# Will this change to a Trainium2 kernel pass its check?

The kernel runs 4 model parts in a row (aimv2, gmlpb, mamba370, rnnt) on the 8 cores of one Trainium2 chip. It is written with Tile and Bass and kept as a source tree under src/, which a build step joins into one file. The check builds it, runs it in the instruction-level simulator with the race detector on, and compares the outputs with a reference. The source before the change passes.

## The change

~~~diff
--- a/src/aimv2/attend.py
+++ b/src/aimv2/attend.py
@@ -54,10 +54,13 @@
         k, s, nc, b = self.k, self.s, self.k.nc, block(t)
         s.need(nc.tensor, f"C{t}_0", f"C{t}_1", "EV0", "EV1", "EV2")
         at = 128 * t - BLOCKS[b][0]
-        if at == 0:
+        if at == 0 and b < 2:
             s.take(nc.tensor, SUMS, f"PD{b}")
+            self.sums = k.bank[SUMS]
+        elif at == 0:
+            self.sums = self.take(f"P{t}", f"PD{b}")
         for r in range(TILES):
-            last = nc.tensor.matmul(k.bank[SUMS][:, at:at + 128], k["v"][:, r, :], k[f"pT{t % NT}"][:, r, :], start=r == 0, stop=r == TILES - 1)
+            last = nc.tensor.matmul(self.sums[:, at:at + 128], k["v"][:, r, :], k[f"pT{t % NT}"][:, r, :], start=r == 0, stop=r == TILES - 1)
         s.mark(f"P{t}", k.pe, last)
     def close(self, b):
         k, s, nc, (c0, n) = self.k, self.s, self.k.nc, BLOCKS[b]
@@ -84,7 +87,7 @@
         s.need(nc.vector, f"P{(BLOCKS[b][0] + BLOCKS[b][1]) // 128 - 1}", f"CN{b}")
         for blk, lo, cols, name, core, cores, off, w in CLASSES:
             if blk == b:
-                out, cells = k[name][:, core:core + cores, off:off + w], [t[:, lo:lo + cols] for t in (k.bank[SUMS], k["rb"])]
+                out, cells = k[name][:, core:core + cores, off:off + w], [t[:, lo:lo + cols] for t in (k.bank[SUMS] if b < 2 else self.sums, k["rb"])]
                 if w == A:
                     out, cells = out.rearrange("p c (i j) -> p c i j", i=STEPS), [t.rearrange("p (i c j) -> p c i j", i=STEPS, c=CORES) for t in cells]
                 else:
--- a/src/aimv2/attention.py
+++ b/src/aimv2/attention.py
@@ -8,16 +8,17 @@
 from src.common.lanes import Steps
 from src.common.pe import warm
 from src.common.section import behind, finished, section
-from src.gmlpb import offset
 from src.gmlpb.position import Turn, permute
 WEIGHTS = {1: "k", 2: "q", 3: "v"}
 FRONT = ("SQ0", "SQ1", "RT0", "SC0", "RT1", "T0", "SC1", "T1", "D0", "SQ2", "Wk", "D1", "RT2", "SC2", "k0a", "SQ3", "T2", "Wq", "RT3", "Ek0a",
          "D2", "q0a", "SC3", "SQ5", "T3", "Eq0a", "SQ4", "D3", "RT4", "SQ6", "SC4", "k0b", "SC5", "Ek0b", "T4", "SQ7", "q0b", "SQ8", "D4", "T5",
          "Eq0b", "RT6", "SC6", "D5", "SC7", "T6", "V0", "D6", "SQ9", "T7", "V1", "RT8", "D7", "SC8", "V2", "SC9", "T8", "D8", "V3", "T9", "k1", "D9",
          "Ek1", "EV0", "M0_0", "R0_0", "k2", "Ek2", "M0_1", "R0_1", "M0_2", "R0_2", "G0", "M1_0", "R1_0", "M1_1", "R1_1")
-BEHIND = {0: ("V4", "V5"), 1: ("V6", "V7", "EV1", "q1", "Eq1"), 2: ("V8", "V9", "EV2"), 5: ("CP0",), 6: ("q2", "Eq2"), 9: ("CP1",)}
-ACT_FIRST = {6: ("CN0",), 10: ("CN1",)}
-DVE_EARLY = {5: ("CL0",), 7: ("PD0",), 9: ("CL1",), 11: ("PD1",)}
+BEHIND = {0: ("q1",), 1: ("V4", "V5", "V6", "V7"), 2: ("V8", "V9"), 5: ("q2",), 6: ("CP0",), 10: ("CP1",)}
+ACT_FIRST = {7: ("CN0",)}
+ACT_AMONG = {1: ("Eq1",), 2: ("EV1",), 3: ("EV2",), 6: ("Eq2",)}
+DVE_EARLY = {7: ("PD0",)}
+DVE_LAST = {5: ("CL0",), 9: ("CL1",)}
 def frames():
     out = []
     for f in range(TILES + 1):
@@ -27,7 +28,7 @@
             out += [f"{step}{f}_{j}" for j in range(2) for step in "MR"]
         out += DVE_EARLY.get(f, ())
         if before:
-            out.append(f"X{f - 1}_0")
+            out += [f"X{f - 1}_0", *ACT_AMONG.get(f, ())]
         if last:
             out += [f"T{f - 2}_0", f"C{f - 2}_0", f"T{f - 2}_1"]
         if before:
@@ -36,10 +37,11 @@
             out.append(f"C{f - 2}_1")
         if here and f:
             out += [f"M{f}_2", f"R{f}_2", f"G{f}"]
+        out += DVE_LAST.get(f, ())
         if f >= 3:
             out.append(f"P{f - 3}")
         out += BEHIND.get(f, ())
-    return out + ["CL2", "T9_0", "C9_0", "T9_1", "C9_1", "PD1", "P8", "CP2", "CN2", "P9", "PD2"]
+    return out + ["CN1", "CL2", "T9_0", "C9_0", "T9_1", "C9_1", "PD1", "P8", "CP2", "CN2", "P9", "PD2"]
 def attention(k):
     nc = k.nc
     with section(k, "aimv2_attention"):
@@ -67,7 +69,7 @@
         heads.scale("v", w["v"], nc.gpsimd, k.pool)
         steps = {"SQ": norm.square, "RT": norm.root, "SC": norm.scale, "D": norm.drain, "V": heads.values, "EV": heads.values_out,
                  "M": attend.scores, "R": attend.reduce, "G": attend.gather, "X": attend.weights, "T": norm.turn, "C": attend.copy, "P": attend.product,
-                 "CL": attend.close, "CP": attend.spread, "CN": attend.spread_out, "PD": attend.place, "WS": lambda t: offset.row_sum(k, s, t)}
+                 "CL": attend.close, "CP": attend.spread, "CN": attend.spread_out, "PD": attend.place}
         def run(names):
             for name in names:
                 if name in ("Wk", "Wq"):
@@ -100,20 +102,16 @@
         vector_lane.hold(nc.tensor, rows)
         spread = vectors.spread_out(k, banks[4], vectors.spread(k, banks[4]))
         turn.tiles(banks[0:4], 4)
-        run([f"WS{t}" for t in (4, 5, 6, 7, 0, 1, 2, 3)])
         s.need(nc.gpsimd, "V9", "q2")
         permute(k, range(4))
-        for h in range(2):
-            k.stream.release(f"wp{h}", k.pool, k.pool.n if h == 0 else permuted, also=[s.at[f"WS{4 * h + 3}"]])
-        k.stream.issue("gu5")
+        left = k.pool.n
         vector_lane.hold(nc.gpsimd, rows)
-        diagonal = offset.diagonal(k, s)
         turned = [turn.copy(nc.vector, k.dve) for _ in range(4)]
         k.act.hold(nc.tensor, spread)
         s.need(nc.tensor, "PD1", "PD2")
         columns = vectors.turn(k, k.bank[5:7])
         warm(k, k.bank[7], 5)
-        finished(k, ["wsum", "wdiag", "prow"], (k.pool, diagonal))
+        finished(k, ["wp0", "wp1", "prow"], (k.pool, left), (vector_lane, rows))
         finished(k, "wposT", turned[-1])
         finished(k, "send1a", s.at["PD1"])
         finished(k, "send1b", s.at["PD2"])
--- a/src/aimv2/dense.py
+++ b/src/aimv2/dense.py
@@ -3,6 +3,7 @@
 from src.aimv2.project import Own
 from src.common import vectors
 from src.common.dims import ACT, GELU, LN_EXP, SILU
+from src.common.lanes import Steps
 from src.common.section import behind as ending, finished, section
 from src.gmlpb import dense_in, offset
 from src.gmlpb.loads import constants
@@ -14,6 +15,12 @@
     nc = k.nc
     with section(k, "aimv2_dense"):
         own, turn = Own(k), Turn(k)
+        sums = Steps(k)
+        for h in (1, 0):
+            for c in range(4):
+                offset.row_sum(k, sums, 4 * h + c)
+            k.stream.release(f"wp{h}", *sums.at[f"WS{4 * h + 3}"])
+        diagonal = offset.diagonal(k, sums)
         k.stream.issue("wzv")
         rows = constants(k, k.io[0])
         own.last_sums()
@@ -54,6 +61,7 @@
         seconds = [k.bank[b] for b in (5, 7, 0)]
         dense_in.open_second(k, seconds)
         places = [k.bank[b] for b in (1, 2, 3, 6)]
+        k.pool.hold(nc.tensor, diagonal)
         counts += [offset.product(k, i, places[i]) for i in range(3)]
         ready = dense_in.norm_in(k, [(lambda i=i, p=p: first_out(k, 0, *p, counts[i]), p[1]) for i, p in enumerate(pieces)], k.bank[4])
         nc.scalar.preload_act_table_set(GELU)
~~~

## Review

The diff moves the row sums WS and the diagonal from src/aimv2/attention.py to src/aimv2/dense.py, reorders the frames and takes a bank by self.take for block 2. Starting from the hunks in src/aimv2/attention.py: what do FRONT, the frame tables and the steps table look like before the change?

~~~text
$ cat -n src/aimv2/attention.py | sed -n '1,80p'
1	from src.aimv2.attend import Attend
2	from src.aimv2.config import TILES
3	from src.aimv2.loads import gain, own_rows, qkv_weight, x_tile
4	from src.aimv2.norm import Norm
5	from src.aimv2.qkv import Heads
6	from src.common import consts, vectors
7	from src.common.dims import LN_EXP
8	from src.common.lanes import Steps
9	from src.common.pe import warm
10	from src.common.section import behind, finished, section
11	from src.gmlpb import offset
12	from src.gmlpb.position import Turn, permute
13	WEIGHTS = {1: "k", 2: "q", 3: "v"}
14	FRONT = ("SQ0", "SQ1", "RT0", "SC0", "RT1", "T0", "SC1", "T1", "D0", "SQ2", "Wk", "D1", "RT2", "SC2", "k0a", "SQ3", "T2", "Wq", "RT3", "Ek0a",
15	         "D2", "q0a", "SC3", "SQ5", "T3", "Eq0a", "SQ4", "D3", "RT4", "SQ6", "SC4", "k0b", "SC5", "Ek0b", "T4", "SQ7", "q0b", "SQ8", "D4", "T5",
16	         "Eq0b", "RT6", "SC6", "D5", "SC7", "T6", "V0", "D6", "SQ9", "T7", "V1", "RT8", "D7", "SC8", "V2", "SC9", "T8", "D8", "V3", "T9", "k1", "D9",
17	         "Ek1", "EV0", "M0_0", "R0_0", "k2", "Ek2", "M0_1", "R0_1", "M0_2", "R0_2", "G0", "M1_0", "R1_0", "M1_1", "R1_1")
18	BEHIND = {0: ("V4", "V5"), 1: ("V6", "V7", "EV1", "q1", "Eq1"), 2: ("V8", "V9", "EV2"), 5: ("CP0",), 6: ("q2", "Eq2"), 9: ("CP1",)}
19	ACT_FIRST = {6: ("CN0",), 10: ("CN1",)}
20	DVE_EARLY = {5: ("CL0",), 7: ("PD0",), 9: ("CL1",), 11: ("PD1",)}
21	def frames():
22	    out = []
23	    for f in range(TILES + 1):
24	        here, before, last = f < TILES, f >= 1, f >= 2
25	        out += ACT_FIRST.get(f, ())
26	        if here and f > 1:
27	            out += [f"{step}{f}_{j}" for j in range(2) for step in "MR"]
28	        out += DVE_EARLY.get(f, ())
29	        if before:
30	            out.append(f"X{f - 1}_0")
31	        if last:
32	            out += [f"T{f - 2}_0", f"C{f - 2}_0", f"T{f - 2}_1"]
33	        if before:
34	            out += [f"X{f - 1}_1", f"X{f - 1}_2"]
35	        if last:
36	            out.append(f"C{f - 2}_1")
37	        if here and f:
38	            out += [f"M{f}_2", f"R{f}_2", f"G{f}"]
39	        if f >= 3:
40	            out.append(f"P{f - 3}")
41	        out += BEHIND.get(f, ())
42	    return out + ["CL2", "T9_0", "C9_0", "T9_1", "C9_1", "PD1", "P8", "CP2", "CN2", "P9", "PD2"]
43	def attention(k):
44	    nc = k.nc
45	    with section(k, "aimv2_attention"):
46	        s = Steps(k)
47	        norm, attend = Norm(k, s), Attend(k, s, range(5))
48	        heads = Heads(k, s)
49	        nc.scalar.preload_act_table_set(LN_EXP)
50	        ready = consts.first(k)
51	        ga, w, own_lane, vector_lane = k.io[TILES], dict(zip("kqv", k.io[TILES + 1:TILES + 4])), k.io[TILES + 4], k.io[TILES + 5]
52	        for i in range(TILES):
53	            x_tile(k, i)
54	            if i == 0:
55	                gain(k, ga)
56	            if i in WEIGHTS:
57	                qkv_weight(k, WEIGHTS[i], w[WEIGHTS[i]])
58	        k.stream.issue("wo0")
59	        k.core = nc.sync.partition_id()
60	        k.stream.issue("gate4")
61	        k.pool.hold(nc.tensor, ready)
62	        k.pool.hold(nc.scalar, ready)
63	        k.pool.hold(nc.vector, ready)
64	        warm(k, k.bank[7], 8)
65	        ga.hold(nc.gpsimd)
66	        s.mark("ga", k.pool, nc.gpsimd.tensor_copy(k["ga"][:], k["garows"][:]))
67	        heads.scale("v", w["v"], nc.gpsimd, k.pool)
68	        steps = {"SQ": norm.square, "RT": norm.root, "SC": norm.scale, "D": norm.drain, "V": heads.values, "EV": heads.values_out,
69	                 "M": attend.scores, "R": attend.reduce, "G": attend.gather, "X": attend.weights, "T": norm.turn, "C": attend.copy, "P": attend.product,
70	                 "CL": attend.close, "CP": attend.spread, "CN": attend.spread_out, "PD": attend.place, "WS": lambda t: offset.row_sum(k, s, t)}
71	        def run(names):
72	            for name in names:
73	                if name in ("Wk", "Wq"):
74	                    heads.scale(name[1], w[name[1]], nc.vector, k.dve)
75	                elif name[0] in "kq":
76	                    heads.project(name)
77	                elif name[0:2] in ("Ek", "Eq"):
78	                    heads.project_out(name[1:])
79	                else:
80	                    kind = name.rstrip("0123456789_")
~~~

Lines 1 to 80 hold FRONT, the old frame tables and the steps table, but not the banks and finished calls. The hunk in src/aimv2/attend.py gives product a slot from self.take. How do take, product, close and spread claim banks and wait?

~~~text
$ cat -n src/aimv2/attend.py | sed -n '1,80p'
1	from src.aimv2.config import BLOCKS, CLASSES, TILES
2	from src.aimv2.plan import NP, NT
3	from src.aimv2.qkv import chunk
4	from src.common.dims import A, ACT, ALU, AX, BF16, CORES, STEPS
5	TURNED, SUMS = (5, 6), 7
6	HALVES = (0, 4, TILES)
7	def block(t):
8	    return next(b for b, (c0, n) in enumerate(BLOCKS) if c0 <= 128 * t < c0 + n)
9	class Attend:
10	    def __init__(self, k, s, banks):
11	        self.k, self.s, self.banks, self.turn, self.bank = k, s, banks, 0, {}
12	    def take(self, name, reader):
13	        b = self.bank[name] = self.banks[self.turn % len(self.banks)]
14	        self.turn += 1
15	        self.s.take(self.k.nc.tensor, b, reader)
16	        return self.k.bank[b]
17	    def scores(self, t, j):
18	        k, s, nc, (c0, n) = self.k, self.s, self.k.nc, BLOCKS[j]
19	        s.need(nc.tensor, chunk("q", t), *sorted({chunk("k", r) for r in range(c0 // 128, (c0 + n) // 128)}))
20	        bank = self.take(f"M{t}_{j}", f"X{t}_{j}")
21	        s.mark(f"M{t}_{j}", k.pe, nc.tensor.matmul(bank[:, 0:n], k["qT"][:, 128 * t:128 * t + 128], k["kT"][:, c0:c0 + n], start=True, stop=True))
22	    def reduce(self, t, j):
23	        k, s, n = self.k, self.s, BLOCKS[j][1]
24	        s.need(k.nc.vector, f"M{t}_{j}")
25	        s.mark(f"R{t}_{j}", k.dve, k.nc.vector.tensor_reduce(k["mx"][:, t, j:j + 1], k.bank[self.bank[f"M{t}_{j}"]][:, 0:n], AX.X, ALU.max, negate=True))
26	    def gather(self, t):
27	        k, s, mx = self.k, self.s, self.k["mx"]
28	        s.need(k.nc.vector, *[f"R{t}_{j}" for j in range(3)])
29	        s.mark(f"G{t}", k.dve, k.nc.vector.scalar_tensor_tensor(k["nm"][:, t:t + 1], mx[:, t, 0:1], mx[:, t, 1:2], mx[:, t, 2:3], ALU.min, ALU.min))
30	    def weights(self, t, j):
31	        k, s, nc, (c0, n) = self.k, self.s, self.k.nc, BLOCKS[j]
32	        s.need(nc.scalar, f"G{t}")
33	        if j == 0:
34	            s.take(nc.scalar, f"p{t % NP}", f"T{t}_1")
35	        src = k.bank[self.bank[f"M{t}_{j}"]][:, 0:n]
36	        s.mark(f"X{t}_{j}", k.act, nc.scalar.activation(k[f"p{t % NP}"][:, c0:c0 + n], src, ACT.Exp, bias=k["nm"][:, t:t + 1], accum_out=k["sums"][:, t, j:j + 1]))
37	    def turned(self, t, h):
38	        k, s, nc, bank = self.k, self.s, self.k.nc, TURNED[h]
39	        s.need(nc.tensor, f"X{t}_{2 * h}")
40	        s.take(nc.tensor, bank, f"C{t}_{h}")
41	        ps = k.bank[bank][:].bitcast(BF16)
42	        for i, r in enumerate(range(*HALVES[h:h + 2])):
43	            last = nc.tensor.transpose(ps[:, 128 * i:128 * i + 128], k[f"p{t % NP}"][:, 128 * r:128 * r + 128], k["ident"][:])
44	        s.mark(f"T{t}_{h}", k.pe, last)
45	    def copy(self, t, h):
46	        k, s, nc = self.k, self.s, self.k.nc
47	        engine, lane, copy = (nc.vector, k.dve, nc.vector.tensor_copy) if h else (nc.scalar, k.act, nc.scalar.copy)
48	        s.need(engine, f"T{t}_{h}")
49	        s.take(engine, f"pT{t % NT}_{h}", f"P{t}")
50	        lo, hi = HALVES[h:h + 2]
51	        src = k.bank[TURNED[h]][:].bitcast(BF16)[:, 0:128 * (hi - lo)].rearrange("p (r q) -> p r q", q=128)
52	        s.mark(f"C{t}_{h}", lane, copy(k[f"pT{t % NT}"][:, lo:hi, :], src))
53	    def product(self, t):
54	        k, s, nc, b = self.k, self.s, self.k.nc, block(t)
55	        s.need(nc.tensor, f"C{t}_0", f"C{t}_1", "EV0", "EV1", "EV2")
56	        at = 128 * t - BLOCKS[b][0]
57	        if at == 0:
58	            s.take(nc.tensor, SUMS, f"PD{b}")
59	        for r in range(TILES):
60	            last = nc.tensor.matmul(k.bank[SUMS][:, at:at + 128], k["v"][:, r, :], k[f"pT{t % NT}"][:, r, :], start=r == 0, stop=r == TILES - 1)
61	        s.mark(f"P{t}", k.pe, last)
62	    def close(self, b):
63	        k, s, nc, (c0, n) = self.k, self.s, self.k.nc, BLOCKS[b]
64	        t0, t1 = c0 // 128, (c0 + n) // 128
65	        s.need(nc.vector, *[f"X{t}_{j}" for t in range(t0, t1) for j in range(3)])
66	        k.dve.hold(nc.vector, k.dve(nc.vector.tensor_reduce(k["rinv"][:, t0:t1], k["sums"][:, t0:t1, 0:3], AX.X, ALU.add)))
67	        k.dve.hold(nc.vector, k.dve(nc.vector.reciprocal(k["rinv"][:, t0:t1], k["rinv"][:, t0:t1])))
68	        s.take(nc.vector, "diag", f"CP{b}")
69	        for t in range(t0, t1):
70	            last = nc.vector.tensor_scalar(k["diag"][:, t - t0, :], k["ident"][:], k["rinv"][:, t:t + 1], None, ALU.mult)
71	        s.mark(f"CL{b}", k.dve, last)
72	    def spread(self, b):
73	        k, s, cnt = self.k, self.s, BLOCKS[b][1] // 128
74	        s.need(k.nc.tensor, f"CL{b}")
75	        s.take(k.nc.tensor, TURNED[1], f"CN{b}")
76	        s.mark(f"CP{b}", k.pe, k.nc.tensor.matmul(k.bank[TURNED[1]][:, 0:128 * cnt], k["ones"][:], k["diag"][:, 0:cnt, :], start=True, stop=True))
77	    def spread_out(self, b):
78	        k, s, n = self.k, self.s, BLOCKS[b][1]
79	        s.need(k.nc.scalar, f"CP{b}")
80	        s.take(k.nc.scalar, "rb", f"PD{b}")
~~~

The banks and finished calls of the section, past line 80 of src/aimv2/attention.py, are still open. What does the rest of run, and of the section down to the finished calls, hold and release?

~~~text
$ cat -n src/aimv2/attention.py | sed -n '80,140p'
80	                    kind = name.rstrip("0123456789_")
81	                    at = [int(n) for n in name[len(kind):].split("_")]
82	                    (attend.turned if kind == "T" and len(at) == 2 else steps[kind])(*at)
83	        pid = nc.gpsimd.partition_id()
84	        rows = vectors.load(k, vector_lane, pid)
85	        run(FRONT)
86	        s.need(nc.gpsimd, "SQ7")
87	        k.pool.hold(nc.gpsimd)
88	        consts.rest(k)
89	        k.pool.hold(nc.gpsimd)
90	        permute(k, range(4, 8))
91	        permuted = k.pool.n
92	        s.need(nc.gpsimd, "SC9")
93	        own = own_rows(k, own_lane, pid)
94	        run(frames())
95	        k.pe.hold(nc.sync)
96	        k.stream.issue("up4")
97	        turn, banks = Turn(k), k.bank[0:5]
98	        s.need(nc.tensor, "X9_2", "CN2")
99	        k.pool.hold(nc.tensor, permuted)
100	        vector_lane.hold(nc.tensor, rows)
101	        spread = vectors.spread_out(k, banks[4], vectors.spread(k, banks[4]))
102	        turn.tiles(banks[0:4], 4)
103	        run([f"WS{t}" for t in (4, 5, 6, 7, 0, 1, 2, 3)])
104	        s.need(nc.gpsimd, "V9", "q2")
105	        permute(k, range(4))
106	        for h in range(2):
107	            k.stream.release(f"wp{h}", k.pool, k.pool.n if h == 0 else permuted, also=[s.at[f"WS{4 * h + 3}"]])
108	        k.stream.issue("gu5")
109	        vector_lane.hold(nc.gpsimd, rows)
110	        diagonal = offset.diagonal(k, s)
111	        turned = [turn.copy(nc.vector, k.dve) for _ in range(4)]
112	        k.act.hold(nc.tensor, spread)
113	        s.need(nc.tensor, "PD1", "PD2")
114	        columns = vectors.turn(k, k.bank[5:7])
115	        warm(k, k.bank[7], 5)
116	        finished(k, ["wsum", "wdiag", "prow"], (k.pool, diagonal))
117	        finished(k, "wposT", turned[-1])
118	        finished(k, "send1a", s.at["PD1"])
119	        finished(k, "send1b", s.at["PD2"])
120	        finished(k, ["rows", "cols", "urows", "ucols"], (vector_lane, rows), (k.dve, columns))
121	        finished(k, ["brows", "blhs", "spread", "h0"], (vector_lane, rows), (k.act, spread))
122	        finished(k, ["xo_0", "xo_1"], (own_lane, own))
123	        finished(k, [f"bank{b}" for b in range(8)], (k.pe, k.pe.n), turned[-1], (k.dve, columns), (k.act, spread))
124	        behind(k)
~~~

Attend.take rotates over range(5), line 98 of src/aimv2/attention.py waits for X9_2 and CN2 but not PD2, and then banks[0:4] and banks[4] are written. Hazards: (a) block 2's sums slot overwritten before PD2; (b) lost or cyclic orders in the reordered frames; (c) wp0, wp1, wsum, wdiag freed or read early; (d) gu5 no longer issued there; (e) WS steps and PSUM in src/aimv2/dense.py. How do Steps.take, need and mark work?

~~~text
$ cat -n src/common/lanes.py | sed -n '1,80p'
1	class Lane:
2	    def __init__(self, tc, name):
3	        self.sem, self.n, self.seen = tc.alloc_semaphore(name), 0, {}
4	    def restart(self):
5	        self.n, self.seen = 0, {}
6	    def __call__(self, inst, by=1):
7	        inst.then_inc(self.sem, by)
8	        self.n += by
9	        return self.n
10	    def dma(self, inst):
11	        return self(inst, 16)
12	    def hold(self, engine, count=None):
13	        count = self.n if count is None else count
14	        if count > self.seen.get(engine.engine, 0):
15	            engine.wait_ge(self.sem, count)
16	            self.seen[engine.engine] = count
17	class Ring:
18	    def __init__(self, items):
19	        self.items, self.turn = list(items), -1
20	        self.credit = [None] * len(self.items)
21	    def take(self, *engines):
22	        self.turn += 1
23	        credit = self.credit[self.turn % len(self.items)]
24	        for lane, count in credit or ():
25	            for engine in engines:
26	                lane.hold(engine, count)
27	        return self.items[self.turn % len(self.items)]
28	    def give(self, *credit):
29	        self.credit[self.turn % len(self.items)] = credit
30	class Steps:
31	    def __init__(self, k):
32	        self.k, self.at, self.reader = k, {}, {}
33	    def need(self, engine, *names):
34	        for name in names:
35	            lane, count = self.at[name]
36	            lane.hold(engine, count)
37	    def mark(self, name, lane, inst):
38	        self.at[name] = (lane, lane(inst))
39	    def take(self, engine, buffer, reader):
40	        if buffer in self.reader:
41	            self.need(engine, self.reader[buffer])
42	        self.reader[buffer] = reader
~~~

Hazard (a) depends on which slot the P8 claim gets, so on each earlier step that advances a rotation. The import in src/aimv2/attention.py names src/aimv2/qkv.py as the home of Heads. Which banks do project, project_out, values and values_out claim and wait for?

~~~text
$ cat -n src/aimv2/qkv.py | sed -n '1,75p'
1	from src.aimv2.config import CHUNKS, SCALE, VTILES
2	from src.common.dims import ALU
3	BANK = {"k0a": 2, "q0a": 3, "k0b": 2, "q0b": 3, "k1": 2, "k2": 3, "q1": 5, "q2": 6}
4	VBANK = (4, 6, 7)
5	class Heads:
6	    def __init__(self, k, s):
7	        self.k, self.s = k, s
8	    def scale(self, w, lane, engine, mine):
9	        k, s, t = self.k, self.s, self.k["wqkv"][:, "qkv".index(w)]
10	        lane.hold(engine)
11	        s.need(engine, "ga")
12	        if engine is k.nc.vector:
13	            last = engine.tensor_tensor(t, t, k["garows"][:].unsqueeze(2).to_broadcast([128, 8, 128]), ALU.mult)
14	        else:
15	            for kt in range(8):
16	                last = engine.tensor_scalar(t[:, kt], t[:, kt], k["ga"][:, kt:kt + 1], None, ALU.mult)
17	        s.mark("W" + w, mine, last)
18	    def project(self, name):
19	        k, s, nc, (c0, n) = self.k, self.s, self.k.nc, CHUNKS[name[1:]]
20	        s.need(nc.tensor, "W" + name[0], *[f"D{i}" for i in range(c0 // 128, (c0 + n) // 128)])
21	        s.take(nc.tensor, BANK[name], "E" + name)
22	        for kt in range(8):
23	            last = nc.tensor.matmul(k.bank[BANK[name]][:, 0:n], k["wqkv"][:, "qkv".index(name[0]), kt, :], k["hT"][:, kt, c0:c0 + n], start=kt == 0, stop=kt == 7)
24	        s.mark(name, k.pe, last)
25	    def project_out(self, name):
26	        k, s, nc, (c0, n) = self.k, self.s, self.k.nc, CHUNKS[name[1:]]
27	        s.need(nc.scalar, name)
28	        s.mark("E" + name, k.act, nc.scalar.mul(k[name[0] + "T"][:, c0:c0 + n], k.bank[BANK[name]][:, 0:n], SCALE if name[0] == "q" else 1.0))
29	    def values(self, i):
30	        k, s, nc, g = self.k, self.s, self.k.nc, i // 4
31	        bank, at = k.bank[VBANK[g]], 128 * (i % 4)
32	        s.need(nc.tensor, "Wv", f"D{i}")
33	        if i % 4 == 0:
34	            s.take(nc.tensor, VBANK[g], f"EV{g}")
35	        for kt in range(8):
36	            last = nc.tensor.matmul(bank[:, at:at + 128], k["hT"][:, kt, 128 * i:128 * i + 128], k["wqkv"][:, 2, kt, :], start=kt == 0, stop=kt == 7)
37	        s.mark(f"V{i}", k.pe, last)
38	    def values_out(self, g):
39	        k, s, nc, (r0, cnt) = self.k, self.s, self.k.nc, VTILES[g]
40	        s.need(nc.scalar, f"V{r0 + cnt - 1}")
41	        s.mark(f"EV{g}", k.act, nc.scalar.copy(k["v"][:, r0:r0 + cnt, :], k.bank[VBANK[g]][:, 0:128 * cnt].rearrange("p (r e) -> p r e", e=128)))
42	def chunk(w, tile):
43	    return f"E{w}{next(c for c, (c0, n) in CHUNKS.items() if c0 <= 128 * tile < c0 + n)}"
~~~

Hazards (c) and (e) depend on what row_sum and diagonal read, write and wait for, since the diff now calls them from src/aimv2/dense.py. What do these and offset.product do in src/gmlpb/offset.py?

~~~text
$ cat -n src/gmlpb/offset.py | sed -n '1,70p'
1	from src.common.dims import A, AB, ABC, ACT, ALU, CORES
2	from src.common.vectors import B_S
3	from src.gmlpb.config import parts
4	def row_sum(k, s, t):
5	    nc, name = k.nc, f"wp{t // 4}"
6	    k.stream.ready(nc.scalar, name)
7	    s.take(nc.scalar, "junk", f"WS{t}")
8	    s.mark(f"WS{t}", k.act, nc.scalar.activation(k["junk"][0:ABC, 0:768], k[name][:, t % 4, :], ACT.Copy, accum_out=k["wsum"][:, t:t + 1]))
9	def diagonal(k, s):
10	    g, d, copy = k.nc.gpsimd, k["wdiag"], k.nc.gpsimd.tensor_copy
11	    s.need(g, "WS3", "WS7")
12	    g.tensor_tensor(d[0:ABC], k["ident"][0:ABC, 0:ABC].unsqueeze(1).to_broadcast([ABC, CORES, ABC]), k["wsum"][:].unsqueeze(2).to_broadcast([ABC, CORES, ABC]), ALU.mult)
13	    out, src = d[ABC:ABC + 1], k["prow"][ABC:ABC + 1, :]
14	    copy(out[:, :, 0:A].rearrange("o c (i j) -> o c i j", i=10), src[:, 0:480].rearrange("o (i c j) -> o c i j", i=10, c=CORES))
15	    copy(out[:, :, A:AB], src[:, 480:512].rearrange("o (c r) -> o c r", c=CORES))
16	    return k.pool(copy(out[:, :, AB:ABC], src[:, 512:768].rearrange("o (c r) -> o c r", c=CORES)))
17	def product(k, i, bank):
18	    q, th = divmod(i, 2)
19	    for rows, cols in parts(q):
20	        last = k.nc.tensor.matmul(bank[rows, 0:384], k["spread"][0:ABC + 1, B_S][:, cols], k["wdiag"][:, 4 * th:4 * th + 4, :], start=True, stop=True)
21	    return k.pe(last)
22	def product_out(k, i, bank, count, engine, lane):
23	    q, th = divmod(i, 2)
24	    k.pe.hold(engine, count)
25	    copy = engine.copy if engine is k.nc.scalar else engine.tensor_copy
26	    return lane, lane(copy(k["goff"][:, q, 384 * th:384 * th + 384], bank[:, 0:384]))
~~~

Steps.take waits for the previous reader alone; its next claimer waits if it asks through take. M claims number 10 tiles times 3, so turns 0 to 29, and P8 gets turn 30: 30 mod 5 is 0, bank 0. Hazard (a) is now bank 0. Which banks does Turn.tiles write, in what order, and what does it wait for?

~~~text
$ cat -n src/gmlpb/position.py | sed -n '1,70p'
1	from src.common.dims import ABC, BF16
2	from src.gmlpb.config import RUN, RUNS
3	def permute(k, tiles):
4	    g, copy = k.nc.gpsimd, k.nc.gpsimd.tensor_copy
5	    for t in tiles:
6	        name = f"wp{t // 4}"
7	        k.stream.ready(g, name)
8	        src, out = k[name][:, t % 4, :], k[f"wpp{t}"][:].rearrange("p q (c t) -> p q c t", t=RUN)
9	        last = src[:, 512:768].rearrange("p (c r) -> p c r", c=8)
10	        copy(out[:, :, :, 0:10], src[:, 0:480].rearrange("p (i c j) -> p j c i", i=10, c=8))
11	        copy(out[:, 0:4, :, 10], src[:, 480:512].rearrange("p (c r) -> p r c", c=8))
12	        copy(out[:, 4:6, :, 10], last[:, :, 0:2].rearrange("p c r -> p r c"))
13	        k.pool(copy(out[:, :, :, 11:16], last[:, :, 2:32].rearrange("p c (t q) -> p q c t", q=RUNS)))
14	class Turn:
15	    def __init__(self, k):
16	        self.k, self.open = k, []
17	    def tiles(self, banks, first):
18	        k = self.k
19	        for t, bank in enumerate(banks, first):
20	            ps = bank[:].bitcast(BF16)[:, 0:RUNS * ABC].rearrange("p (q t) -> p q t", q=RUNS)
21	            for q in range(RUNS):
22	                last = k.nc.tensor.transpose(ps[:, q], k[f"wpp{t}"][:, q, :], k["ident"][0:ABC, 0:ABC])
23	            self.open.append((t, ps, k.pe(last)))
24	    def copy(self, engine, lane):
25	        k = self.k
26	        t, ps, count = self.open.pop(0)
27	        k.pe.hold(engine, count)
28	        copy = engine.copy if engine is k.nc.scalar else engine.tensor_copy
29	        return lane, lane(copy(k["wposT"][:, :, ABC * t:ABC * t + ABC], ps))
~~~

For hazard (a), the end of src/aimv2/attend.py from line 81 decides which instructions PD2 is, what it waits for and when it reads the sums. What do spread_out and place do there, with which engine and mark?

~~~text
$ cat -n src/aimv2/attend.py | sed -n '77,110p'
77	    def spread_out(self, b):
78	        k, s, n = self.k, self.s, BLOCKS[b][1]
79	        s.need(k.nc.scalar, f"CP{b}")
80	        s.take(k.nc.scalar, "rb", f"PD{b}")
81	        s.mark(f"CN{b}", k.act, k.nc.scalar.copy(k["rb"][:, 0:n], k.bank[TURNED[1]][:, 0:n]))
82	    def place(self, b):
83	        k, s, nc = self.k, self.s, self.k.nc
84	        s.need(nc.vector, f"P{(BLOCKS[b][0] + BLOCKS[b][1]) // 128 - 1}", f"CN{b}")
85	        for blk, lo, cols, name, core, cores, off, w in CLASSES:
86	            if blk == b:
87	                out, cells = k[name][:, core:core + cores, off:off + w], [t[:, lo:lo + cols] for t in (k.bank[SUMS], k["rb"])]
88	                if w == A:
89	                    out, cells = out.rearrange("p c (i j) -> p c i j", i=STEPS), [t.rearrange("p (i c j) -> p c i j", i=STEPS, c=CORES) for t in cells]
90	                else:
91	                    cells = [t.rearrange("p (c l) -> p c l", l=w) for t in cells]
92	                last = nc.vector.tensor_tensor(out, *cells, ALU.mult)
93	        s.mark(f"PD{b}", k.dve, last)
~~~

For hazard (a), lines 98 to 102 of src/aimv2/attention.py call vectors.spread on banks[4] before turn.tiles, and may bring a wait. For the turns, the BLOCKS table matters. Which lines define the BLOCKS and CLASSES values, and which hold or need on nc.tensor?

~~~text
$ grep -rnE '^(BLOCKS|CLASSES|TILES|CHUNKS|VTILES|NP|NT)\b|def (spread|spread_out|turn|load)\b|\.(hold|need)\(.*tensor|TILES *=|"?rb"?.*place' src
src/aimv2/down.py:4:TILES = 22
src/aimv2/down.py:9:            k.dve.hold(nc.tensor, late[1])
src/aimv2/norm.py:30:    def turn(self, i):
src/aimv2/norm.py:32:        s.need(nc.tensor, f"SC{i}")
src/aimv2/config.py:3:TILES = 10
src/aimv2/config.py:4:CHUNKS = {"0a": (0, 256), "0b": (256, 256), "1": (512, 512), "2": (1024, 256)}
src/aimv2/config.py:5:BLOCKS = [(0, 512), (512, 512), (1024, 256)]
src/aimv2/config.py:6:VTILES = [(0, 4), (4, 4), (8, 2)]
src/aimv2/config.py:7:CLASSES = [(0, 0, 480, "send1a", 0, 8, 0, A), (0, 480, 32, "send1a", 0, 8, A, B), (1, 0, 256, "send1a", 0, 8, AB, C),
src/aimv2/project.py:16:        k.dve.hold(nc.scalar, k.dve(nc.vector.tensor_tensor(k["x1_1"][:], k.bank[2][:], k["xo_1"][:], ALU.add)))
src/aimv2/project.py:24:        k.dve.hold(nc.scalar, k.dve(nc.vector.tensor_tensor(k["x1_0"][:, cols], k.bank[n][0:ABC, :], k["xo_0"][:, cols], ALU.add)))
src/aimv2/project.py:32:        k.act.hold(nc.tensor, self.squared)
src/aimv2/project.py:38:        k.dve.hold(nc.tensor, self.last_scaled)
src/aimv2/project.py:56:    def turn(self, banks):
src/aimv2/project.py:59:            k.dve.hold(nc.tensor, self.scaled[n])
src/aimv2/dense.py:29:            lane.hold(nc.tensor, c)
src/aimv2/dense.py:47:        copied[0].hold(nc.tensor, copied[1])
src/aimv2/dense.py:48:        k.dve.hold(nc.tensor, ready[-2])
src/aimv2/dense.py:52:        k.io[0].hold(nc.tensor, rows)
src/aimv2/dense.py:60:        k.dve.hold(nc.tensor, ready - 4)
src/aimv2/dense.py:74:            lane.hold(nc.tensor, c)
src/aimv2/dense.py:76:        k.act.hold(nc.tensor, done[1])
src/aimv2/dense.py:85:        turned[0].hold(nc.tensor, turned[1])
src/aimv2/attention.py:61:        k.pool.hold(nc.tensor, ready)
src/aimv2/attention.py:98:        s.need(nc.tensor, "X9_2", "CN2")
src/aimv2/attention.py:99:        k.pool.hold(nc.tensor, permuted)
src/aimv2/attention.py:100:        vector_lane.hold(nc.tensor, rows)
src/aimv2/attention.py:112:        k.act.hold(nc.tensor, spread)
src/aimv2/attention.py:113:        s.need(nc.tensor, "PD1", "PD2")
src/aimv2/attend.py:19:        s.need(nc.tensor, chunk("q", t), *sorted({chunk("k", r) for r in range(c0 // 128, (c0 + n) // 128)}))
src/aimv2/attend.py:39:        s.need(nc.tensor, f"X{t}_{2 * h}")
src/aimv2/attend.py:55:        s.need(nc.tensor, f"C{t}_0", f"C{t}_1", "EV0", "EV1", "EV2")
src/aimv2/attend.py:66:        k.dve.hold(nc.vector, k.dve(nc.vector.tensor_reduce(k["rinv"][:, t0:t1], k["sums"][:, t0:t1, 0:3], AX.X, ALU.add)))
src/aimv2/attend.py:72:    def spread(self, b):
src/aimv2/attend.py:74:        s.need(k.nc.tensor, f"CL{b}")
src/aimv2/attend.py:77:    def spread_out(self, b):
src/aimv2/qkv.py:20:        s.need(nc.tensor, "W" + name[0], *[f"D{i}" for i in range(c0 // 128, (c0 + n) // 128)])
src/aimv2/qkv.py:32:        s.need(nc.tensor, "Wv", f"D{i}")
src/aimv2/gate_up.py:58:        lane.hold(nc.tensor, c)
src/common/vectors.py:24:def load(k, lane, pid):
(82 lines in all)
~~~

Hazard (a): Turn.tiles writes bank 0 first and holds nothing; place reads the bank on nc.vector after P9 and CN2. Frame order (b): in list order each need finds its mark earlier. What remains for (a) is whether vectors.spread or spread_out brings a wait of nc.tensor on k.dve. What do they contain?

~~~text
$ cat -n src/common/vectors.py | sed -n '14,75p'
14	    "brows": (RECV + 10240, [65, 202], BF16),
15	    "blhs": (RECV + 10752, [65, 128], BF16),
16	    "spread": (CONST + 4672, [128, 202], BF16),
17	    "prow": (RECV + 8704, [128, 768], BF16),
18	    "hf": (CONST + 4352, [128, 4], F32),
19	    "h0": (CONST + 1664, [SEQ, 512], BF16),
20	    "ghalf": (CONST + 4640, [128, 4], F32),
21	}
22	def column(k, name, n):
23	    return k["cols"][:, FIRST[name]:FIRST[name] + n]
24	def load(k, lane, pid):
25	    nc, ins, rows = k.nc, k.ins, k["rows"]
26	    start = nc.gpsimd.dma_start
27	    for name, at, cols in (("brows", slice(0, 65), slice(0, 202)), ("blhs", slice(0, 65), slice(0, 128))):
28	        c = k.pool(nc.gpsimd.memset(k[name][at, cols], 0.0))
29	    k.pool.hold(nc.gpsimd, c)
30	    for row, cols in ((0, slice(0, 128)), (32, slice(0, 64)), (64, slice(64, 128))):
31	        k.pool(nc.gpsimd.memset(k["blhs"][row:row + 1, cols], 1.0))
32	    for name, lo in FIRST.items():
33	        if name == "own_g_o":
34	            lane.dma(start(out=rows[lo:lo + 2, :], in_=ins["mamba370_g_o"][bass.ds(pid * 256, 256)].rearrange("(k p) -> k p", p=128)))
35	        elif name != "taps":
36	            src = ins[name].rearrange("(k p) -> k p", p=128)
37	            lane.dma(start(out=rows[lo:lo + src.shape[0], :], in_=src))
38	    taps, lo = ins["mamba370_taps"], FIRST["taps"]
39	    for f in range(2):
40	        lane.dma(start(out=rows[lo + 4 * f:lo + 4 * f + 4, :], in_=taps[:, bass.ds(pid * 256 + 128 * f, 128)]))
41	        lane.dma(start(out=rows[lo + 8 + 4 * f:lo + 12 + 4 * f, :], in_=taps[:, 2048 + 128 * f:2176 + 128 * f]))
42	    b_in = ins["gmlpb_b_in0"][0:1536]
43	    lane.dma(start(out=k["urows"][0:8, :], in_=b_in.rearrange("(c f) -> c f", f=192)[:, 0:128]))
44	    lane.dma(start(out=k["urows"][8:12, :].rearrange("j (h f) -> j h f", h=2), in_=b_in.rearrange("(j h f) -> j h f", h=2, f=192)[:, :, 128:192]))
45	    g, b = (ins[f"gmlpb_{n}_s0"][bass.ds(pid * 192, 192)] for n in "gb")
46	    lane.dma(start(out=k["urows"][12:13, :], in_=g[0:128].unsqueeze(0)))
47	    for i in range(2):
48	        lane.dma(start(out=k["urows"][13:14, 64 * i:64 * i + 64], in_=g[128:192].unsqueeze(0)))
49	    lane.dma(start(out=k["brows"][0:1, B_S], in_=b.unsqueeze(0)))
50	    lane.dma(start(out=k["prow"][96:97, :], in_=ins["gmlpb_b_pos0"].rearrange("t o -> o t")))
51	    for n, cols in (("dt_bias", DT_BIAS), ("a_log", A_LOG)):
52	        lane.dma(start(out=k["brows"][0:1, cols], in_=ins[f"mamba370_{n}"].unsqueeze(0)))
53	    for i in range(2):
54	        lane.dma(start(out=k["brows"][32 + 32 * i:33 + 32 * i, SKIP], in_=ins["mamba370_skip"].rearrange("(f i) -> i f", i=2)[i:i + 1], allow_slow_non_contiguous=True))
55	    lane.dma(start(out=k["h0"][:], in_=ins["rnnt_h0"]))
56	    return lane.n
57	def spread(k, bank):
58	    return k.pe(k.nc.tensor.matmul(bank[:, 0:202], k["blhs"][:], k["brows"][:], start=True, stop=True))
59	def spread_out(k, bank, count):
60	    k.pe.hold(k.nc.scalar, count)
61	    k.act.hold(k.nc.scalar, k.act(k.nc.scalar.copy(k["spread"][:], bank[:, 0:202])))
62	    return k.act(k.nc.scalar.copy(k["spread"][96:97, B_S], k["ones"][96:97, 0:1].to_broadcast([1, 192])))
63	def turn(k, banks):
64	    view, c = flip(k, banks[0], k["rows"], ROWS, 1)
65	    flip_out(k, k["cols"][:].unsqueeze(1), view, c)
66	    view, c = flip(k, banks[1], k["urows"], 14, 1)
67	    return flip_out(k, k["ucols"][:].unsqueeze(1), view, c)
~~~

Hazards (c), (d) and (e) depend on where the tiles wp0, wp1, wsum, wdiag and junk are placed and released, and where gu5 is issued, since the diff drops that issue. Which lines over src name them, with the stream's methods?

~~~text
$ grep -rnE 'wsum|wdiag|"junk"|gu5|"?wp[01{]|prow|def (release|issue|ready|finished|section|behind)|stream\.(release|issue)' src
src/aimv2/down.py:38:def release(k, *pieces):
src/aimv2/down.py:41:            k.stream.release(f"down{n}{j}", k.pe, k.pe.n)
src/aimv2/norm.py:18:            s.take(nc.scalar, "junk", f"SQ{i}")
src/aimv2/norm.py:19:            s.mark(f"SQ{i}", k.act, nc.scalar.activation(k["junk"][:], xt[:], ACT.Square, scale=1 / 32, accum_out=out))
src/aimv2/project.py:28:                k.stream.release(f"wo{j}", k.pe, c)
src/aimv2/plan.py:15:    "junk": (W + 34816, [128, DIM], BF16),
src/aimv2/dense.py:17:        k.stream.issue("wzv")
src/aimv2/dense.py:24:        k.stream.issue("wpg")
src/aimv2/dense.py:37:        def behind(g):
src/aimv2/dense.py:39:                k.stream.issue(ISSUE[g])
src/aimv2/dense.py:81:        k.stream.issue("wout1")
src/aimv2/attention.py:58:        k.stream.issue("wo0")
src/aimv2/attention.py:60:        k.stream.issue("gate4")
src/aimv2/attention.py:96:        k.stream.issue("up4")
src/aimv2/attention.py:107:            k.stream.release(f"wp{h}", k.pool, k.pool.n if h == 0 else permuted, also=[s.at[f"WS{4 * h + 3}"]])
src/aimv2/attention.py:108:        k.stream.issue("gu5")
src/aimv2/attention.py:116:        finished(k, ["wsum", "wdiag", "prow"], (k.pool, diagonal))
src/aimv2/loads.py:13:FIRST += [("gu5", [128, 2, 8, 256], _two(2560, 256))]
src/aimv2/gate_up.py:13:    return "gu5", k["gu5"][:, which, :, 128 * (f - 20):128 * (f - 20) + 128]
src/aimv2/gate_up.py:28:                k.stream.release(f"{m}{f // 4}", k.pe, k.pe.n)
src/aimv2/gate_up.py:30:                k.stream.release("gu5", k.pe, k.pe.n)
src/common/section.py:3:def section(k, name):
src/common/section.py:18:def finished(k, names, *at):
src/common/section.py:25:def behind(k):
src/common/stream.py:25:    def issue(self, upto):
src/common/stream.py:34:    def ready(self, engine, *names):
src/common/stream.py:38:    def release(self, name, lane, count, last=True, also=()):
src/common/vectors.py:17:    "prow": (RECV + 8704, [128, 768], BF16),
src/common/vectors.py:50:    lane.dma(start(out=k["prow"][96:97, :], in_=ins["gmlpb_b_pos0"].rearrange("t o -> o t")))
src/gmlpb/dense_in.py:61:        k.stream.release(f"win{j}", pe, pe.n)
src/gmlpb/plan.py:11:    "wsum": (CONST + 4448, [ABC, CORES], F32),
src/gmlpb/plan.py:12:    "wdiag": (W + 62720, [ABC + 1, CORES, ABC], BF16),
src/gmlpb/dense_out.py:27:                k.stream.issue("down11")
src/gmlpb/dense_out.py:32:            k.stream.release(f"wout{h}", pe, c)
src/gmlpb/offset.py:5:    nc, name = k.nc, f"wp{t // 4}"
src/gmlpb/offset.py:7:    s.take(nc.scalar, "junk", f"WS{t}")
src/gmlpb/offset.py:8:    s.mark(f"WS{t}", k.act, nc.scalar.activation(k["junk"][0:ABC, 0:768], k[name][:, t % 4, :], ACT.Copy, accum_out=k["wsum"][:, t:t + 1]))
src/gmlpb/offset.py:10:    g, d, copy = k.nc.gpsimd, k["wdiag"], k.nc.gpsimd.tensor_copy
src/gmlpb/offset.py:12:    g.tensor_tensor(d[0:ABC], k["ident"][0:ABC, 0:ABC].unsqueeze(1).to_broadcast([ABC, CORES, ABC]), k["wsum"][:].unsqueeze(2).to_broadcast([ABC, CORES, ABC]), ALU.mult)
src/gmlpb/offset.py:13:    out, src = d[ABC:ABC + 1], k["prow"][ABC:ABC + 1, :]
(54 lines in all)
~~~

vectors.spread and spread_out bring no wait of nc.tensor on k.dve, so (a) stands unordered. For (c) and (d), the grep gave the old wp releases and gu5 issue, with junk at W + 34816 and wdiag at W + 62720. How do issue, ready and release order loads, and can the dropped gu5 issue block or fail?

~~~text
$ cat -n src/common/stream.py | sed -n '1,60p'
1	from src.common.arena import RING, SLOT, SLOTS
2	from src.common.lanes import Lane
3	from src.common.section import finished
4	class Stream:
5	    def __init__(self, k, loads, slots):
6	        self.k, self.loads, self.next = k, loads, 0
7	        self.lane = [Lane(k.tc, f"slot{s}") for s in range(SLOTS + 1)]
8	        self.slot = {load[0]: s for load, s in zip(loads, slots, strict=True)}
9	        self.holder, self.freed = {}, set()
10	        self.credit, self.arrival = {}, {}
11	        k.lanes += self.lane
12	        k.loose |= set(self.lane)
13	    def restart(self):
14	        self.credit, self.arrival = {}, {}
15	    def take(self, engine):
16	        name, shape, _ = self.loads[self.next]
17	        s = self.slot[name]
18	        old = self.holder.get(s)
19	        assert old is None or old in self.freed, f"{name} would overwrite {old}, which is still in use"
20	        for lane, count in self.credit.pop(s, ()):
21	            lane.hold(engine, count)
22	        self.holder[s] = name
23	        self.next += 1
24	        return self.k.place(name, RING + SLOT * s, shape)
25	    def issue(self, upto):
26	        k = self.k
27	        while upto not in self.holder.values() or self.holder[self.slot[upto]] != upto:
28	            name, _, parts = self.loads[self.next]
29	            t, lane = self.take(k.nc.sync), self.lane[self.slot[name]]
30	            for where, src in parts(k):
31	                lane.dma(k.nc.sync.dma_start(out=t[where], in_=src))
32	            self.arrival[name] = lane.n
33	            finished(k, name, (lane, lane.n))
34	    def ready(self, engine, *names):
35	        for name in names:
36	            if name in self.arrival:
37	                self.lane[self.slot[name]].hold(engine, self.arrival[name])
38	    def release(self, name, lane, count, last=True, also=()):
39	        s = self.slot[name]
40	        arrived = [(self.lane[s], self.arrival[name])] if name in self.arrival else []
41	        finished(self.k, name, *arrived, (lane, count), *also)
42	        if last:
43	            self.credit[s] = ((lane, count), *also)
44	            self.freed.add(name)
~~~

The last lines show that issue walks the loads in order up to its name and asserts that a slot was freed, and release frees it. So issue("wzv") after both releases in the diff can also carry gu5 if gu5 comes first; the load order was not read. Hazards (c) and (e) also stay open, as section.py and the junk region's other users were not read. Hazard (a) is closed against the change. What does the check report?

## Verdict

1. The change gives block 2's sums a rotating bank instead of bank 7, reorders the frames, and moves WS, the wp releases and diagonal to dense.py.
2. Before, P8 and P9 wrote bank 7 and PD2 read it. The Turn tiles went to banks 0 to 3, and bank 7 was next written by warm after the PD1, PD2 wait (attention.py:113-115).
3. Now attend.py:13 picks the bank: 10 tiles times 3 scores use turns 0 to 29, P8 has turn 30, and 30 mod 5 is 0. Its take waits for X8_1, which is sound.
4. attention.py:98-100 makes nc.tensor wait for X9_2, CN2, permuted and rows. vectors.spread writes bank 4, then turn.tiles writes bank 0 (position.py:19-22) with no hold. PD2 reads bank 0 on nc.vector after P9 and CN2 (attend.py:84-92). The PD2 wait comes later, at line 113. The transposes of wpp4 can overwrite the sums while PD2 reads: a data race. This weighs most.
5. Frame order: every need in the new list finds an earlier mark, including Eq1, EV1, EV2, Eq2, CN0, PD0, CN1 and PD1, so no cycle appears among them.
6. Still open: the gu5 position in the load order, the ordering of the pool reads of wp0 and wp1 across the section edge, since the new credit names only WS, and the junk and wdiag regions in dense. These look likely sound and weigh less.

Forecast: data race.

## The check

~~~text
tile_stack_aimv2_gmlpb_mamba370_rnnt.py: 51 modules, 2275 lines
E   concourse.bass_interp.WorkerRaceCondition: Worker process crashed during simulation: 1 (exit code 1), 2 (exit code 1), 3 (exit code 1), 4 (exit code 1), 5 (exit code 1), 6 (exit code 1), 7 (exit code 1), 8 (exit code 1)
E   Worker 1 raised bass_rust.PsumBankConflict: PSUM bank conflict (core 0): DVE READ(bank0) and the earlier PE WRITE(bank0) both use PSUM bank 0, partitions 0-31, and nothing orders them: the earlier instruction is PE instruction #471 and engine DVE is only synchronized with PE instructions through #465. Two engines may not access one 2048-byte PSUM bank within the same 32-partition quadrant at the same time, reads included and whether or not their bytes overlap (here partitions 0-127 on PE and 0-127 on DVE): the bank is one single-ported RAM per partition and the hardware does not arbitrate. On trn2 the NEFF runs to completion and NRT reports TRAINIUM_NC_ERROR_TYPE_PSUM_COLLISION (NRT_EXEC_COMPLETED_WITH_ERR, code 1004), a colliding read can return corrupted data and a colliding Activation or DVE write is mostly dropped; measured for every pairing of a PE write, an Activation read or write and a DVE read or write in one block, clean across quadrants and across banks. Order the two with a semaphore wait, or put them on different banks. (neuron-cc's scheduler fences such pairs, in a 
E   Prior Instruction I-1243 :  PE Matmult out=[dt.bfloat16@bank0_set+384:[[1024, 128], [1, 96]]] in=[dt.bfloat16@timed_kernel/ident_101_set:[[128, 96], [1, 96]], dt.bfloat16@timed_kernel/wpp4_610_set+512:[[768, 96], [1, 128]]] start_tensor_calc=True stop_tensor_calc=True is_transpose=True tile_size=(128, 128) tile_position=(0, 0)  layer=timed_kernel
E   Current Instruction I-1226 : DVE TensorTensor wait:S[act]>=77 out=[dt.bfloat16@timed_kernel/send1b_1195_set+256:[[512, 128], [1, 256]]] in=[dt.float32@bank0_set:[[512, 128], [1, 256]], dt.float32@timed_kernel/rb_970_set:[[512, 128], [1, 256]]] op=AluOpType.mult  update:S[dve]++1 layer=timed_kernel
E   Prior WRITE AP: PhysicalAccessPattern(ap=[[1024, 128], [1, 96]], offset=384, dtype=dt.bfloat16, dynamic_ap_info=None, memref='bank0', memsetref='bank0_set', shape_register=None, bass_ap=None)
E   Current READ AP: PhysicalAccessPattern(ap=[[512, 128], [1, 256]], offset=0, dtype=dt.float32, dynamic_ap_info=None, memref='bank0', memsetref='bank0_set', shape_register=None, bass_ap=None)
E   Prior Instruction Traceback:
E     File "test_sim_stack_aimv2_gmlpb_mamba370_rnnt.py", line 1161, in test_tile_stack_aimv2_gmlpb_mamba370_rnnt
E       _rtest()
E     File "test_sim_stack_aimv2_gmlpb_mamba370_rnnt.py", line 867, in test_tile_stack_aimv2_gmlpb_mamba370_rnnt
E       _ret = tile_stack_aimv2_gmlpb_mamba370_rnnt_kernel(tc, ins, outs)
E     File "src/main.py:26, in tile_stack_aimv2_gmlpb_mamba370_rnnt_kernel
E       schedule__run(k)
E     File "src/schedule.py:25, in schedule__run
E       aimv2_attention__attention(k)
E     File "src/aimv2/attention.py:104, in aimv2_attention__attention
E       turn.tiles(banks[0:4], 4)
E     File "src/gmlpb/position.py:22, in tiles
E       last = k.nc.tensor.transpose(ps[:, q], k[f"wpp{t}"][:, q, :], k["ident"][0:common_dims__ABC, 0:common_dims__ABC])
E   Current Instruction Traceback:
E     File "test_sim_stack_aimv2_gmlpb_mamba370_rnnt.py", line 1161, in test_tile_stack_aimv2_gmlpb_mamba370_rnnt
E       _rtest()
E     File "test_sim_stack_aimv2_gmlpb_mamba370_rnnt.py", line 867, in test_tile_stack_aimv2_gmlpb_mamba370_rnnt
E       _ret = tile_stack_aimv2_gmlpb_mamba370_rnnt_kernel(tc, ins, outs)
E     File "src/main.py:26, in tile_stack_aimv2_gmlpb_mamba370_rnnt_kernel
E       schedule__run(k)
E     File "src/schedule.py:25, in schedule__run
E       aimv2_attention__attention(k)
E     File "src/aimv2/attention.py:96, in aimv2_attention__attention
E       run(aimv2_attention__frames())
E     File "src/aimv2/attention.py:84, in run
E       (attend.turned if kind == "T" and len(at) == 2 else steps[kind])(*at)
E     File "src/aimv2/attend.py:95, in place
E       last = nc.vector.tensor_tensor(out, *cells, common_dims__ALU.mult)
E   (The other workers' errors are in this exception's `raised`, and on stderr.)
1 failed
~~~

## Finding the cause

The run confirmed the race on bank 0: the transpose of wpp4 writes it while the DVE TensorTensor of PD2 reads the sums there, DVE being synchronized only through PE instruction 465. The question is whether giving bank 0 to the last of the four turned tiles, behind a PD2 wait, removes the conflict.

The message names PE Matmult I-1243, a transpose of wpp4 into bank 0 from turn.tiles(banks[0:4], 4) in src/aimv2/attention.py, and DVE TensorTensor I-1226 of place, reading bank 0 into send1b. The new self.take(f"P{t}", f"PD{b}") in src/aimv2/attend.py brings this about: the 30 score claims use turns 0 to 29 over range(5), so P8 gets turn 30 and bank 0. Before the change the sums of block 2 lay in bank 7. The tensor engine waits only for X9_2, CN2, permuted and rows before the tiles, writes the spread into bank 4 and starts tile 4 in bank 0. The PD2 wait stands after the tiles, so the transposes are unordered with the read. Filling banks 1 to 3 first and waiting for PD2 only before bank 0 orders them.

~~~diff
--- a/src/aimv2/attention.py
+++ b/src/aimv2/attention.py
@@ -101,7 +101,9 @@
         k.pool.hold(nc.tensor, permuted)
         vector_lane.hold(nc.tensor, rows)
         spread = vectors.spread_out(k, banks[4], vectors.spread(k, banks[4]))
-        turn.tiles(banks[0:4], 4)
+        turn.tiles(banks[1:4], 4)
+        s.need(nc.tensor, "PD2")
+        turn.tiles(banks[0:1], 7)
         s.need(nc.gpsimd, "V9", "q2")
         permute(k, range(4))
         left = k.pool.n
~~~

The bank 0 conflict should be gone, and the check likely passes. PD2 waits for P9 and CN2, which stand ahead of the tiles, so the new wait closes no cycle. A remaining risk is in the moved row sums in src/aimv2/dense.py, whose memory placement was not fully read.

~~~text
tile_stack_aimv2_gmlpb_mamba370_rnnt.py: 51 modules, 2277 lines
Relative error of output 0 in the simulator: 3.613e-03
Relative error of output 1 in the simulator: 5.555e-03
Relative error of output 2 in the simulator: 7.398e-03
Relative error of output 3 in the simulator: 8.639e-03
1 passed
~~~

## Why

In the changed src/aimv2/attend.py, product claims block 2's sums through self.take. The 30 score claims use turns 0 to 29 over range(5), so P8 gets turn 30, bank 0; the old code used bank 7. In src/aimv2/attention.py, turn.tiles(banks[0:4], 4) transposed wpp4 into bank 0, while the wait for PD2 stood further down. The run stopped with PsumBankConflict between that PE write and the DVE read in place. The patch put tiles 4 to 6 into banks 1 to 3 and waited for PD2 before tile 7 went into bank 0; that run passed. Order and wait changed together, so the runs do not isolate them.

Turn.tiles takes no wait of its own: the conflict came where it wrote the bank of block 2's sums with PD2 unordered; the source before kept those sums in another bank, and the version that passed waited for PD2 first.

Read before the verdict: src/aimv2/attention.py:1-80, src/aimv2/attend.py:1-80, src/aimv2/attention.py:80-140, src/common/lanes.py:1-80, src/aimv2/qkv.py:1-75, src/gmlpb/offset.py:1-70, src/gmlpb/position.py:1-70, src/aimv2/attend.py:77-110, src/common/vectors.py:14-75, src/common/stream.py:1-60.
